# Will this change to a Trainium2 kernel pass its check?

The kernel runs 3 model parts in a row (bitnet, griffin, tinyllama) on the 8 cores of one Trainium2 chip. It is written with Tile and Bass and kept as a source tree under src/, which a build step joins into one file. The check builds it, runs it in the instruction-level simulator with the race detector on, and compares the outputs with a reference. The source before the change passes.

## The change

~~~diff
--- a/src/bitnet/blocks.py
+++ b/src/bitnet/blocks.py
@@ -1,5 +1,5 @@
 from concourse import bass
-from src.bitnet.config import FF_BLOCKS, FF_TAIL, KV_OWN, TOKENS
+from src.bitnet.config import KV_OWN, TOKENS
 from src.common.dims import CORES
 def size(g):
     return TOKENS[g][1]
@@ -22,13 +22,9 @@
     name, at = (("ex_a", 7680), ("ex_b", 6400), ("ex_b", 7680))[g]
     return k.ex.view(name, 2 * KV_OWN, at, rows=size(g))
 def mix_landing(k, g):
-    return k.ex.view("ex_a", 5 * size(g) // 2, 3 * CORES * TOKENS[g][0])
+    return k.ex.view("ex_a", 5 * size(g) // 2, CORES * part(g).start)
 def x2_landing(k, g):
     return k.ex.view("ex_b", 5 * size(g) // 2, CORES * part(g).start) if g < 2 else k.ex.view("ex_a", 5 * size(g) // 2, 7680)
-def hid_landing(k, g):
-    return k.ex.view("ex_a", FF_BLOCKS * size(g), FF_BLOCKS * CORES * TOKENS[g][0])
-def tail_landing(k, g):
-    return k.ex.view("ex_t", size(g), CORES * TOKENS[g][0], rows=FF_TAIL)
 def moving(every, g):
     s = inner(size(g))
     full = [(2 * r + j, every[:, r, s[j]]) for j in range(2) for r in range(CORES)]
--- a/src/bitnet/down.py
+++ b/src/bitnet/down.py
@@ -1,34 +1,34 @@
-from src.bitnet.blocks import hid_landing, mine, parts, size, tail_landing
+from src.bitnet.blocks import mix_landing, parts, size, whole
 from src.bitnet.config import FF_BLOCKS, TOKENS
 from src.common.dims import ALU, CORES, P
 from src.common.matmul import Turns, accumulate
-def pieces(k, g, ready=lambda: None):
+def project(k, g):
     nc, ar, n = k.nc, k.ar, size(g)
-    x2, y = parts(ar.sb("b_x2"), g), parts(ar.sb("b_y"), g)
-    hid, tail = hid_landing(k, g), tail_landing(k, g)
-    inner = [slice(i * n, (i + 1) * n) for i in range(FF_BLOCKS)]
-    def halved():
-        h, ht = ar.sb(f"b_hidh{g}"), ar.sb(f"b_hidth{g}")
-        for i, at in enumerate(inner):
-            nc.vector.tensor_copy(h[:, i], hid[:, :, at][:, :, mine(k, n)])
-        nc.vector.tensor_copy(ht[:], tail[:, :, mine(k, n)])
-        out = [(ar.sb("b_wdx")[:, r, i, :], h[:, i, r, :]) for i in range(FF_BLOCKS) for r in range(CORES)]
-        return out + [(ar.sb("b_wdtx")[:, r, :], ht[:, r, :]) for r in range(CORES)]
-    def full(j):
-        cols = slice(j * P, j * P + P)
-        out = [(ar.sb("b_wd")[:, r, i, cols], hid[:, r, at]) for i, at in enumerate(inner) for r in range(CORES)]
-        return out + [(ar.sb("b_wdt")[:, r, cols], tail[:, r, :]) for r in range(CORES)]
-    def block(j):
-        pairs = halved() if j == 2 else full(j)
-        ps = ar.bank("b_down2" if g == 2 else "b_down", j, (P, n if j < 2 else n // 2), k.f32)
-        accumulate(nc, ps[:], pairs)
-        nc.vector.tensor_tensor(y[j], ps[:], x2[j], ALU.add)
-        if j == 1:
-            ready()
-    return [lambda j=j: block(j) for j in range(3)]
-def group(k, g, ready=lambda: None):
-    for piece in pieces(k, g, ready):
-        piece()
+    hid, mine, per = ar.sb(f"b_hid{g}"), ar.sb(f"b_dpart{g}"), 512 // n
+    acts = [hid[:, i * n : (i + 1) * n] for i in range(FF_BLOCKS)] + [ar.sb(f"b_hidt{g}")[:]]
+    firsts = [*range(0, 16, per), 16]
+    def step(s):
+        first, count = firsts[s], min(per, 4) if s == len(firsts) - 1 else per
+        ps = ar.bank("b_down2" if g == 2 else "b_down", s, (P, per, n), k.f32)
+        for i in range(count):
+            cols = slice((first + i) * P, (first + i + 1) * P)
+            w = [ar.sb("b_wd")[:, c, cols] for c in range(FF_BLOCKS)] + [ar.sb("b_wdt")[:, cols]]
+            accumulate(nc, ps[:, i, :], list(zip(w, acts)))
+        copy = nc.scalar.copy if s % 2 else nc.vector.tensor_copy
+        if first < 16:
+            out = mine[:, first // 2 : (first + count) // 2, : 2 * n]
+            copy(out, ps[:, :count].rearrange("p (s j) t -> p s (j t)", j=2))
+            return
+        out = mine[:, :, 2 * n :].rearrange("p (h q) f -> p q h f", h=2)
+        copy(out, ps[:, :count].rearrange("p q (h f) -> p q h f", h=2))
+        k.ex.scatter(mix_landing(k, g), mine[:])
+    return [lambda s=s: step(s) for s in range(len(firsts))]
+def collect(k, g, ready=lambda: None):
+    ar, got = k.ar, mix_landing(k, g)
+    ps = ar.bank("b_sum", g, (P, 5 * size(g) // 2), k.f32)
+    accumulate(k.nc, ps[:], [(ar.sb("ident")[:], got[:, r, :]) for r in range(CORES)])
+    k.nc.vector.tensor_tensor(whole(k, "b_y", g), ps[:], whole(k, "b_x2", g), ALU.add)
+    ready()
 def rows(k):
     ar = k.ar
     turns = Turns(k.nc, ar, "b_rows")
--- a/src/bitnet/load.py
+++ b/src/bitnet/load.py
@@ -36,14 +36,8 @@
             out.append((t[:, :, i * FF_OWN : (i + 1) * FF_OWN], rows))
         return out
     return pieces
-def down(cols, tail):
-    def pieces(k, t):
-        w = k.ins["bitnet_w_down"].rearrange("(r f) n -> r f n", f=FF_OWN)
-        if tail:
-            return [(t[:], w[:, FF_BLOCKS * P :, :].rearrange("r p n -> p r n")[:, :, cols(k)])]
-        body = w[:, : FF_BLOCKS * P, :].rearrange("r (j p) n -> p r j n", p=P)
-        return [(t[:, r], body[:, r, :, cols(k)]) for r in range(CORES)]
-    return pieces
+def down(k, t):
+    return [(t[:], k.ins["bitnet_w_down"][: FF_BLOCKS * P].rearrange("(i p) n -> p i n", p=P))]
 LOADS = {
     **{f"b_x{b}_{i}": x_rows(b, i) for b in range(3) for i in range(2)}, "b_rope": rope,
     "b_wkv": lambda k, t: [(by_run(t[:, s]), in_runs(k.ins[f"bitnet_w_{n}"], slice(0, KV_OWN))) for s, n in enumerate("kv")],
@@ -52,7 +46,7 @@
     "b_xownb": lambda k, t: [(t[:], k.ins["bitnet_x"][256:T, own(k)])], "b_xext": x_extra,
     "b_wo": square("bitnet_w_o", own), "b_wox": square("bitnet_w_o", extra),
     "b_wgu0": up(0), "b_wgu1": up(1), "b_wgu2": up(2),
-    "b_wd": down(own, False), "b_wdt": down(own, True), "b_wdx": down(extra, False), "b_wdtx": down(extra, True),
+    "b_wd": down, "b_wdt": lambda k, t: [(t[:], k.ins["bitnet_w_down"][FF_BLOCKS * P :])],
 }
 def gains_in(k):
     t = k.ar.sb("b_ga")
--- a/src/bitnet/plan.py
+++ b/src/bitnet/plan.py
@@ -1,7 +1,7 @@
 from src.bitnet.config import CHUNKS, D, FF_BLOCKS, FF_OWN, FF_TAIL, HALF_T, KV_OWN, OWN, PIECES, RUN, T, TOKENS
 from src.common.arena import Item
 from src.common.dims import BF, CORES, F32, P
-from src.common.stages import B_ATTN, B_DOWN, B_IN, B_KV, B_OUT, B_Q, B_UP, G_OUT, G_PROJ, LOAD, T_OUT
+from src.common.stages import B_ATTN, B_DOWN, B_IN, B_KV, B_OUT, B_Q, B_UP, G_GATE, G_OUT, G_PROJ, LOAD, T_OUT
 ITEMS = [
     *(Item(f"b_x{b}_{i}", (m, s.stop - s.start), BF, LOAD, B_IN) for b, (_, m) in enumerate(TOKENS) for i, s in enumerate(PIECES)),
     Item("b_junk", (P, 3, D), BF, B_IN, B_IN),
@@ -33,10 +33,9 @@
     Item("b_wgu1", (P, 8, 2 * FF_OWN), BF, LOAD, G_PROJ),
     Item("b_wgu2", (P, 4, 2 * FF_OWN), BF, LOAD, G_PROJ),
     Item("b_wgut", (P, CHUNKS, P), BF, B_ATTN, G_PROJ),
-    Item("b_wd", (P, CORES, FF_BLOCKS, 256), BF, B_Q, G_OUT),
-    Item("b_wdx", (P, CORES, FF_BLOCKS, P), BF, B_OUT, G_OUT),
-    Item("b_wdt", (FF_TAIL, CORES, 256), BF, B_Q, G_OUT),
-    Item("b_wdtx", (FF_TAIL, CORES, P), BF, B_OUT, G_OUT),
+    Item("b_wd", (P, FF_BLOCKS, D), BF, B_Q, G_GATE),
+    Item("b_wdt", (FF_TAIL, D), BF, B_Q, G_GATE),
+    *(Item(f"b_dpart{g}", (P, CORES, 5 * n // 2), BF, G_PROJ if g == 2 else B_DOWN, G_OUT if g == 2 else B_DOWN) for g, (_, n) in enumerate(TOKENS)),
     Item("b_krot", (P, 3, 2, P), BF, B_Q, B_Q),
     Item("b_ktmp", (P, 3, 4, 2, 64), BF, B_Q, B_Q),
     Item("b_kT", (P, 2, T), BF, B_Q, B_ATTN),
@@ -49,8 +48,6 @@
     Item("b_soft", (P, 4), F32, B_ATTN, B_ATTN, 6),
     Item("b_mix", (P, OWN), BF, B_ATTN, B_UP),
     Item("b_mixh", (P, CHUNKS, HALF_T), BF, B_OUT, B_OUT),
-    *(Item(f"b_hidh{g}", (P, FF_BLOCKS, CORES, n // 2), BF, B_DOWN, G_OUT if g == 2 else B_DOWN) for g, (_, n) in enumerate(TOKENS)),
-    *(Item(f"b_hidth{g}", (FF_TAIL, CORES, n // 2), BF, B_DOWN, G_OUT if g == 2 else B_DOWN) for g, (_, n) in enumerate(TOKENS)),
     Item("b_x2", (P, OWN), F32, B_OUT, G_OUT),
     Item("b_x2g", (P, OWN), BF, B_OUT, B_UP),
     Item("b_sq", (P, OWN), BF, B_OUT, B_UP),
@@ -66,7 +63,7 @@
 BANKS = {
     "b_x": (0, 1, 2, 3), "b_stat": (4,), "b_tables": (5, 6), "b_kv": (7, 0, 1), "b_q": (2, 3, 7),
     "b_s": (0, 1), "b_turn": (2, 3), "b_mix": (4,),
-    "b_out": (6, 7, 5), "b_up": (0, 1, 2, 3, 6, 7), "b_tail": (5,), "b_down": (6, 7, 4),
-    "b_up2": (0, 1, 6, 7, 2, 3), "b_down2": (0, 7, 4), "b_rows": (4, 5),
+    "b_out": (6, 7, 5), "b_up": (0, 1, 2, 3, 6, 7), "b_tail": (5,), "b_down": (6, 7, 5),
+    "b_up2": (0, 1, 6, 7, 2, 3), "b_down2": (0, 7, 4), "b_sum": (2, 3, 4), "b_rows": (4, 5),
 }
 
--- a/src/bitnet/up.py
+++ b/src/bitnet/up.py
@@ -1,4 +1,4 @@
-from src.bitnet.blocks import hid_landing, moving, size, tail_landing, x2_landing
+from src.bitnet.blocks import moving, size, x2_landing
 from src.bitnet.out import rstd_spread, rstd_sum
 from src.bitnet.config import CHUNKS, FF_BLOCKS, FF_OWN, FF_TAIL
 from src.common.dims import ACT, ALU, P
@@ -34,8 +34,6 @@
             rstd_spread(k, g)
             leave(k, g, 0, held[0])
         leave(k, g, j, ps)
-        if j == FF_BLOCKS - 1:
-            send(k, g)
     return [lambda j=j: block(j) for j in range(FF_BLOCKS)] + [lambda: tail(k, g)]
 def group(k, g):
     for piece in pieces(k, g):
@@ -50,15 +48,11 @@
         hooks.get(n, lambda: None)()
     for j in range(FF_BLOCKS):
         leave(k, g, j, ps[j])
-    send(k, g)
     tail(k, g)
-def send(k, g):
-    k.marks[f"hid_{g}"] = k.ex.gather(hid_landing(k, g), k.ar.sb(f"b_hid{g}")[:])
 def tail(k, g):
     ps, out = k.ar.bank("b_tail", 0, (P, size(g)), k.f32), k.ar.sb(f"b_hidt{g}")
     accumulate(k.nc, ps[:], [(k.ar.sb("b_wgut")[:, c, :], a) for c, a in moving(x2_landing(k, g), g)])
     square_relu(k, g, out, out[:], ps, ps, FF_TAIL, 64)
-    k.ex.gather(tail_landing(k, g), out[:])
 def leave(k, g, j, ps):
     hid = k.ar.sb(f"b_hid{g}")
     square_relu(k, g, hid, hid[:, j * size(g) : (j + 1) * size(g)], ps[0], ps[1], P)
--- a/src/common/exchange.py
+++ b/src/common/exchange.py
@@ -2,7 +2,7 @@
 from src.common.dims import BF, CORES, F32, GROUPS, P
 from src.common.stages import LAST, LOAD
 SENDS, PERIODS = 40, 10
-BUFFERS = {"ex_a": (P, 9216, BF), "ex_b": (P, 9216, BF), "ex_t": (48, 2560, BF), "ex_p0": (CORES, 320, F32), "ex_p1": (CORES, 512, F32)}
+BUFFERS = {"ex_a": (P, 9216, BF), "ex_b": (P, 9216, BF), "ex_p0": (CORES, 320, F32), "ex_p1": (CORES, 512, F32)}
 ITEMS = [Item(n, (p, c), t, LOAD, LAST) for n, (p, c, t) in BUFFERS.items()]
 class Exchange:
     def __init__(self, tc, stack, arena):
--- a/src/griffin/plan.py
+++ b/src/griffin/plan.py
@@ -8,8 +8,8 @@
     Item("g_wr", (P, CHUNKS, 256), BF, B_UP, G_GATE),
     Item("g_wi", (P, CHUNKS, 256), BF, B_UP, G_GATE),
     Item("g_wo", (P, CHUNKS, 256), BF, B_UP, G_OUT),
-    Item("g_wg", (P, CHUNKS, FF_OWN), BF, G_GATE, G_UP),
-    Item("g_wm", (P, CHUNKS, FF_OWN), BF, G_GATE, G_UP),
+    Item("g_wg", (P, CHUNKS, FF_OWN), BF, B_DOWN, G_UP),
+    Item("g_wm", (P, CHUNKS, FF_OWN), BF, B_DOWN, G_UP),
     Item("g_wd", (P, FF_BLOCKS, D), BF, G_OUT, G_DOWN),
     Item("g_col", (P, 32), F32, B_UP, G_DOWN),
     Item("g_xg", (P, OWN), BF, B_UP, G_PROJ),
--- a/src/main.py
+++ b/src/main.py
@@ -20,7 +20,7 @@
     return {
         **{f"bitnet_w_{w}": (None, EIGHT) for w in ("k", "v", "gate", "up")},
         **{f"griffin_{w}": (None, EIGHT) for w in ("taps", "w_y", "w_u", "w_r", "w_i", "w_o", "w_mgate", "w_mup")},
-        "griffin_w_mdown": (EIGHT, None),
+        **{w: (EIGHT, None) for w in ("bitnet_w_down", "griffin_w_mdown")},
         **{f"griffin_{v}": (EIGHT,) for v in ("g_a", "b_y", "b_u", "rate", "b_r", "b_i", "b_o", "g_m")},
         "tinyllama_g_a": (EIGHT,),
         "tinyllama_w_o": (None, EIGHT),
--- a/src/schedule.py
+++ b/src/schedule.py
@@ -81,42 +81,44 @@
     k.cols.turn("rows1", "b_s")
     k.nc.gpsimd.memset(k.ar.sb("b_wgut")[:], 0.0)
     out.run(k)
-    k.stream.run("b_wgu1", "b_wgu2", "b_wd", "b_wdt", "b_wdx", "b_wdtx", after="mix")
+    k.stream.run("b_wgu1", "b_wgu2", "b_wd", "b_wdt", after="mix")
     up.pack_tails(k, 0)
     up.by_chunk(k, 0, {1: last_squares, 7: first_norm, 13: first_spread})
     k.cols.turn("rows", "b_s")
     g_tables(k)
     k.stream.run("g_wu", "g_wy", "g_wr", "g_wi", "g_wo")
     up.group(k, 1)
+    out.rstd_sum(k, 2)
+    for g in range(2):
+        for step in down.project(k, g):
+            step()
     k.ex.period()
-    out.rstd_sum(k, 2)
+    out.rstd_spread(k, 2)
     weave = Weave()
     weave.add(up.pieces(k, 2, early=True))
+    k.stream.run("g_wm", "g_wg")
     for h in range(2):
-        down.group(k, h, lambda: enter.ready(k, h))
-        if h == 0:
-            out.rstd_spread(k, 2)
-            weave.fill(2)
+        weave.fill(2)
+        down.collect(k, h, lambda: enter.ready(k, h))
         enter.squares(k, h)
     k.ex.period()
     k.nc.scalar.preload_act_table(ACT.Gelu_apprx_tanh)
     return weave
 def griffin(k, weave):
+    weave.add([*down.project(k, 2), lambda: down.collect(k, 2)])
     proj.run(k, 0)
     weave.fill(1)
     proj.run(k, 1)
     k.nc.scalar.preload_act_table(ACT.Exp)
-    weave.fill(1)
+    weave.fill(2)
     k.ex.period()
-    k.stream.run("g_wm", "g_wg", after="u_1")
     for h in range(2):
         gates.run(k, h)
     k.ex.period()
     t_tables(k)
-    weave.add(down.pieces(k, 2))
     for h in range(2):
         g_out.run(k, h)
-        weave.fill(2)
+        weave.fill(1)
     k.stream.run("g_wd", "t_k", "t_wk1", "t_wv", "t_wq", after="x2b_1")
     down.rows(k)
     for h in range(2):
~~~

## Review

The change replaces gathers of hidden activations by local partial products, a scatter and a sum. First question: what does src/common/exchange.py do for scatter, gather and period, and which semaphores does it use?

~~~text
$ cat -n src/common/exchange.py | sed -n '1,80p'
1	from src.common.arena import Item
2	from src.common.dims import BF, CORES, F32, GROUPS, P
3	from src.common.stages import LAST, LOAD
4	SENDS, PERIODS = 40, 10
5	BUFFERS = {"ex_a": (P, 9216, BF), "ex_b": (P, 9216, BF), "ex_t": (48, 2560, BF), "ex_p0": (CORES, 320, F32), "ex_p1": (CORES, 512, F32)}
6	ITEMS = [Item(n, (p, c), t, LOAD, LAST) for n, (p, c, t) in BUFFERS.items()]
7	class Exchange:
8	    def __init__(self, tc, stack, arena):
9	        self.tc, self.scope, self.ar = tc, stack, arena
10	        self.bufs = [arena.sb(n)[:] for n in BUFFERS]
11	        self.sources, self.count, self.before = [], 0, None
12	    def claim(self, buf):
13	        self.bufs.append(buf)
14	    def open(self):
15	        self.cc = self.scope.enter_context(self.tc.collective(replica_groups=GROUPS, shared_outs=self.bufs, sems=SENDS + PERIODS))
16	        self.free, self.slots = list(self.cc.sems[:SENDS]), list(self.cc.sems[SENDS:])
17	        self.slot = self.slots.pop(0)
18	    def view(self, name, width, at=0, rows=None):
19	        buf = self.ar.sb(name)
20	        n = buf.shape[0] if rows is None else rows
21	        return buf[:n, at : at + CORES * width].rearrange("p (r f) -> p r f", r=CORES)
22	    def _send(self, every, mine, tracked=False, **pattern):
23	        sem, local = self.free.pop(0), None if tracked else self.slot
24	        inc = self.cc.remote_dma_broadcast_einops(every, mine, remote_sem=sem, local_sem=local, **pattern)
25	        sent = self.cc.last_trigger
26	        if not tracked:
27	            self.count += self.tc.nc.gpsimd.remote_dma_broadcast_local_sem_inc
28	            self.sources.append(mine)
29	        self.cc.wait_inc(sem, inc, acquire=[every])
30	        return sent
31	    def _settle(self, period):
32	        slot, count, sources = period
33	        self.cc.wait_inc(slot, count, acquire_for_writing=sources, block_collective=True)
34	    def period(self):
35	        if self.before:
36	            self._settle(self.before)
37	        self.before = (self.slot, self.count, self.sources)
38	        self.slot, self.count, self.sources = self.slots.pop(0), 0, []
39	    def close(self):
40	        self._settle(self.before)
41	        self._settle((self.slot, self.count, self.sources))
42	    def gather(self, every, mine, tracked=False):
43	        return self._send(every, mine, tracked, repeat="R p f -> S p R f")
44	    def scatter(self, every, mine):
45	        return self._send(every, mine, rearrange="R p S f -> S p R f")
46	    def stack(self, every, mine):
47	        return self._send(every, mine, repeat="R p f -> S (R p) f")
~~~

src/common/exchange.py lines 22 to 38 show one remote semaphore for each send, and a period settled one period late by a collective wait at line 33. This look asks which ranges of ex_a and ex_b every landing in src/bitnet/blocks.py covers.

~~~text
$ cat -n src/bitnet/blocks.py | sed -n '1,50p'
1	from concourse import bass
2	from src.bitnet.config import FF_BLOCKS, FF_TAIL, KV_OWN, TOKENS
3	from src.common.dims import CORES
4	def size(g):
5	    return TOKENS[g][1]
6	def span(g):
7	    a, n = TOKENS[g]
8	    return slice(a, a + n)
9	def halves(g):
10	    a, n = TOKENS[g]
11	    return slice(a // 2, (a + n) // 2)
12	def part(g):
13	    a, n = TOKENS[g]
14	    return slice(5 * a // 2, 5 * (a + n) // 2)
15	def inner(n):
16	    return slice(0, n), slice(n, 2 * n), slice(2 * n, 5 * n // 2)
17	def whole(k, name, g):
18	    return k.ar.sb(name)[:, part(g)]
19	def parts(own, g):
20	    return [own[:, part(g)][:, s] for s in inner(size(g))]
21	def kv_landing(k, g):
22	    name, at = (("ex_a", 7680), ("ex_b", 6400), ("ex_b", 7680))[g]
23	    return k.ex.view(name, 2 * KV_OWN, at, rows=size(g))
24	def mix_landing(k, g):
25	    return k.ex.view("ex_a", 5 * size(g) // 2, 3 * CORES * TOKENS[g][0])
26	def x2_landing(k, g):
27	    return k.ex.view("ex_b", 5 * size(g) // 2, CORES * part(g).start) if g < 2 else k.ex.view("ex_a", 5 * size(g) // 2, 7680)
28	def hid_landing(k, g):
29	    return k.ex.view("ex_a", FF_BLOCKS * size(g), FF_BLOCKS * CORES * TOKENS[g][0])
30	def tail_landing(k, g):
31	    return k.ex.view("ex_t", size(g), CORES * TOKENS[g][0], rows=FF_TAIL)
32	def moving(every, g):
33	    s = inner(size(g))
34	    full = [(2 * r + j, every[:, r, s[j]]) for j in range(2) for r in range(CORES)]
35	    return full + [(16 + q, every[:, q::4, s[2]]) for q in range(4)]
36	def mine(k, n, engine=None):
37	    return bass.ds(k.core(engine or k.nc.vector).half * (n // 2), n // 2)
38	def half_moving(k, every, g, t):
39	    n, copy = size(g), k.nc.vector.tensor_copy
40	    s = inner(n)
41	    for j in range(2):
42	        copy(t[:, j:16:2, :], every[:, :, s[j]][:, :, mine(k, n)])
43	    extra = every.rearrange("p (h q) f -> p h q f", h=2)[:, bass.ds(k.core(k.nc.vector).half, 1), :, s[2]]
44	    copy(t[:, 16:, :], extra.squeeze(1))
45	    return [(c, t[:, c, :]) for cs in (range(0, 16, 2), range(1, 16, 2), range(16, 20)) for c in cs]
~~~

This look asks in which order src/schedule.py runs the kernel from line 80 to its end, and where its periods stand.

~~~text
$ cat -n src/schedule.py | sed -n '80,159p'
80	    norm_in.residual(k)
81	    k.cols.turn("rows1", "b_s")
82	    k.nc.gpsimd.memset(k.ar.sb("b_wgut")[:], 0.0)
83	    out.run(k)
84	    k.stream.run("b_wgu1", "b_wgu2", "b_wd", "b_wdt", "b_wdx", "b_wdtx", after="mix")
85	    up.pack_tails(k, 0)
86	    up.by_chunk(k, 0, {1: last_squares, 7: first_norm, 13: first_spread})
87	    k.cols.turn("rows", "b_s")
88	    g_tables(k)
89	    k.stream.run("g_wu", "g_wy", "g_wr", "g_wi", "g_wo")
90	    up.group(k, 1)
91	    k.ex.period()
92	    out.rstd_sum(k, 2)
93	    weave = Weave()
94	    weave.add(up.pieces(k, 2, early=True))
95	    for h in range(2):
96	        down.group(k, h, lambda: enter.ready(k, h))
97	        if h == 0:
98	            out.rstd_spread(k, 2)
99	            weave.fill(2)
100	        enter.squares(k, h)
101	    k.ex.period()
102	    k.nc.scalar.preload_act_table(ACT.Gelu_apprx_tanh)
103	    return weave
104	def griffin(k, weave):
105	    proj.run(k, 0)
106	    weave.fill(1)
107	    proj.run(k, 1)
108	    k.nc.scalar.preload_act_table(ACT.Exp)
109	    weave.fill(1)
110	    k.ex.period()
111	    k.stream.run("g_wm", "g_wg", after="u_1")
112	    for h in range(2):
113	        gates.run(k, h)
114	    k.ex.period()
115	    t_tables(k)
116	    weave.add(down.pieces(k, 2))
117	    for h in range(2):
118	        g_out.run(k, h)
119	        weave.fill(2)
120	    k.stream.run("g_wd", "t_k", "t_wk1", "t_wv", "t_wq", after="x2b_1")
121	    down.rows(k)
122	    for h in range(2):
123	        g_up.run(k, h)
124	        if h == 0:
125	            k.ex.period()
126	        if h == 1:
127	            down.send(k)
128	        g_down.project(k, h)
129	    k.ex.period()
130	    t_load.double_keys(k)
131	    g_down.collect(k, 0, lambda k, j: None)
132	    g_down.rows(k, 0)
133	    cache.turn_keys(k, range(6))
134	    g_down.collect(k, 1, t_enter.ready)
135	    cache.turn_keys(k, range(6, 12))
136	    k.stream.run("t_v", "t_wo", after="y1")
137	    k.sinks[0].store(k.outs[0])
138	    k.nc.scalar.preload_act_table(ACT.Exp)
139	def tinyllama(k):
140	    t_enter.mine(k)
141	    t_qkv.run(k)
142	    g_down.rows(k, 1)
143	    g_down.send(k)
144	    k.sinks[1].store(k.outs[1])
145	    t_attend.run(k)
146	    t_out.send_mix(k)
147	    t_out.project(k)
148	    k.ex.close()
149	    t_out.finish(k)
150	def run(k):
151	    with k.tc.manual_schedule():
152	        griffin(k, bitnet(k))
153	        tinyllama(k)
~~~

This look asks what sizes, stages and banks src/bitnet/plan.py gives to the tensors that the change moves.

~~~text
$ cat -n src/bitnet/plan.py | sed -n '1,75p'
1	from src.bitnet.config import CHUNKS, D, FF_BLOCKS, FF_OWN, FF_TAIL, HALF_T, KV_OWN, OWN, PIECES, RUN, T, TOKENS
2	from src.common.arena import Item
3	from src.common.dims import BF, CORES, F32, P
4	from src.common.stages import B_ATTN, B_DOWN, B_IN, B_KV, B_OUT, B_Q, B_UP, G_OUT, G_PROJ, LOAD, T_OUT
5	ITEMS = [
6	    *(Item(f"b_x{b}_{i}", (m, s.stop - s.start), BF, LOAD, B_IN) for b, (_, m) in enumerate(TOKENS) for i, s in enumerate(PIECES)),
7	    Item("b_junk", (P, 3, D), BF, B_IN, B_IN),
8	    Item("b_wkv", (P, 2, CHUNKS, KV_OWN), BF, LOAD, B_KV),
9	    Item("b_ga", (CHUNKS // RUN, RUN * P), BF, LOAD, B_IN),
10	    Item("b_ga32", (P, CHUNKS), F32, LOAD, B_IN),
11	    Item("b_kvrow", (P, 3, 2, KV_OWN), BF, B_KV, B_ATTN),
12	    Item("b_kvall", (P, 3, 2, 640), BF, B_Q, B_Q),
13	    Item("b_kv", (P, 3, 2, 2, P), BF, B_Q, B_ATTN),
14	    Item("b_xown", (P, 2, 256), BF, LOAD, B_ATTN),
15	    Item("b_xownb", (64, 256), BF, LOAD, B_ATTN),
16	    Item("b_xext", (64, 3, P), BF, LOAD, B_ATTN),
17	    Item("b_xT", (P, CHUNKS, T), BF, B_IN, B_ATTN),
18	    Item("b_xres", (P, OWN), F32, B_IN, B_OUT),
19	    Item("b_stat", (P, 16), F32, LOAD, B_DOWN),
20	    Item("b_rope", (P, 2, 3, 64), BF, LOAD, B_Q),
21	    Item("b_rstd", (P, T), F32, B_IN, B_Q),
22	    Item("b_cosq", (P, T), F32, B_IN, B_ATTN),
23	    Item("b_sinq", (P, T), F32, B_IN, B_ATTN),
24	    Item("b_xTh", (P, CHUNKS, HALF_T), BF, B_KV, B_Q),
25	    Item("b_cosx", (P, HALF_T), F32, B_Q, B_Q),
26	    Item("b_sinx", (P, HALF_T), F32, B_Q, B_Q),
27	    Item("b_turn", (P, T), BF, B_Q, B_ATTN, 6),
28	    Item("b_wq", (P, CHUNKS, 256), BF, LOAD, B_Q),
29	    Item("b_wqx", (P, CHUNKS, P), BF, LOAD, B_ATTN),
30	    Item("b_wo", (P, CHUNKS, 256), BF, LOAD, B_OUT),
31	    Item("b_wox", (P, CHUNKS, P), BF, LOAD, B_OUT),
32	    Item("b_wgu0", (P, 8, 2 * FF_OWN), BF, LOAD, G_PROJ),
33	    Item("b_wgu1", (P, 8, 2 * FF_OWN), BF, LOAD, G_PROJ),
34	    Item("b_wgu2", (P, 4, 2 * FF_OWN), BF, LOAD, G_PROJ),
35	    Item("b_wgut", (P, CHUNKS, P), BF, B_ATTN, G_PROJ),
36	    Item("b_wd", (P, CORES, FF_BLOCKS, 256), BF, B_Q, G_OUT),
37	    Item("b_wdx", (P, CORES, FF_BLOCKS, P), BF, B_OUT, G_OUT),
38	    Item("b_wdt", (FF_TAIL, CORES, 256), BF, B_Q, G_OUT),
39	    Item("b_wdtx", (FF_TAIL, CORES, P), BF, B_OUT, G_OUT),
40	    Item("b_krot", (P, 3, 2, P), BF, B_Q, B_Q),
41	    Item("b_ktmp", (P, 3, 4, 2, 64), BF, B_Q, B_Q),
42	    Item("b_kT", (P, 2, T), BF, B_Q, B_ATTN),
43	    Item("b_qT", (P, 2, T), BF, B_Q, B_ATTN),
44	    Item("b_qx", (P, HALF_T), BF, B_Q, B_ATTN),
45	    Item("b_masks", (64, 2, 192), BF, LOAD, B_IN),
46	    Item("b_maskx", (64, 192), BF, LOAD, B_ATTN),
47	    Item("b_p", (P, T), BF, B_ATTN, B_ATTN, 6),
48	    Item("b_pT", (P, 3, P), BF, B_ATTN, B_ATTN, 3),
49	    Item("b_soft", (P, 4), F32, B_ATTN, B_ATTN, 6),
50	    Item("b_mix", (P, OWN), BF, B_ATTN, B_UP),
51	    Item("b_mixh", (P, CHUNKS, HALF_T), BF, B_OUT, B_OUT),
52	    *(Item(f"b_hidh{g}", (P, FF_BLOCKS, CORES, n // 2), BF, B_DOWN, G_OUT if g == 2 else B_DOWN) for g, (_, n) in enumerate(TOKENS)),
53	    *(Item(f"b_hidth{g}", (FF_TAIL, CORES, n // 2), BF, B_DOWN, G_OUT if g == 2 else B_DOWN) for g, (_, n) in enumerate(TOKENS)),
54	    Item("b_x2", (P, OWN), F32, B_OUT, G_OUT),
55	    Item("b_x2g", (P, OWN), BF, B_OUT, B_UP),
56	    Item("b_sq", (P, OWN), BF, B_OUT, B_UP),
57	    Item("b_part", (1, T), F32, B_OUT, B_UP),
58	    *(Item(f"b_rstd2_{g}", (P, n), F32, B_UP, G_PROJ if g == 2 else B_UP) for g, (_, n) in enumerate(TOKENS)),
59	    Item("b_act", (P, 3, P), F32, B_UP, G_PROJ, 3),
60	    *(Item(f"b_hid{g}", (P, FF_BLOCKS * n), BF, B_UP, G_OUT if g == 2 else B_DOWN) for g, (_, n) in enumerate(TOKENS)),
61	    *(Item(f"b_hidt{g}", (FF_TAIL, n), BF, B_UP, G_OUT if g == 2 else B_DOWN) for g, (_, n) in enumerate(TOKENS)),
62	    Item("b_y", (P, OWN), BF, B_UP, G_OUT),
63	    Item("b_yrow", (P, 3, 256), BF, B_DOWN, T_OUT),
64	    Item("b_yrowx", (64, 3, P), BF, B_DOWN, T_OUT),
65	]
66	BANKS = {
67	    "b_x": (0, 1, 2, 3), "b_stat": (4,), "b_tables": (5, 6), "b_kv": (7, 0, 1), "b_q": (2, 3, 7),
68	    "b_s": (0, 1), "b_turn": (2, 3), "b_mix": (4,),
69	    "b_out": (6, 7, 5), "b_up": (0, 1, 2, 3, 6, 7), "b_tail": (5,), "b_down": (6, 7, 4),
70	    "b_up2": (0, 1, 6, 7, 2, 3), "b_down2": (0, 7, 4), "b_rows": (4, 5),
71	}
~~~

The looks gave the landings at src/bitnet/blocks.py lines 21 to 31, the order in src/schedule.py lines 80 to 153 and the stages in src/bitnet/plan.py. Hazards: reuse of ex_a across cores, shared SBUF bytes after the new stages, banks 5 and 2 to 4, sources reused before their period settles, send order against weave steps. What constants fix the sizes?

~~~text
$ cat -n src/bitnet/config.py | sed -n '1,16p'
1	T, D = 320, 2560
2	CHUNKS = D // 128
3	RUN = 4
4	PIECES = (slice(0, 1024), slice(1024, D))
5	HEAD = 128
6	TOKENS = ((0, 128), (128, 128), (256, 64))
7	HALF_T = T // 2
8	SCALE = 0.088388348
9	EPS = 1e-6
10	OWN = 2 * T + HALF_T
11	KV_OWN = 80
12	FF = 3456
13	FF_OWN = FF // 8
14	FF_BLOCKS = FF_OWN // 128
15	FF_TAIL = FF_OWN - 128 * FF_BLOCKS
16	NEXT_T, NEXT_D = 256, 2048
~~~

This look asks how src/common/arena.py places items by stage, and what happens to two items whose stages do or do not overlap, and how banks rotate.

~~~text
$ cat -n src/common/arena.py | sed -n '1,59p'
1	from dataclasses import dataclass
2	from src.common.dims import row_bytes
3	SBUF_BYTES = 206 * 1024
4	BANK_BYTES = 2048
5	BANKS = 8
6	ALIGN = 64
7	@dataclass(frozen=True)
8	class Item:
9	    name: str
10	    shape: tuple
11	    dtype: object
12	    first: int
13	    last: int
14	    copies: int = 1
15	    def one(self):
16	        return -(-row_bytes(self.shape, self.dtype) // ALIGN) * ALIGN
17	    def bytes(self):
18	        return self.one() * self.copies
19	def pack(items):
20	    placed, offsets = [], {}
21	    for it in sorted(items, key=lambda i: (-i.bytes(), i.first, i.name)):
22	        live = sorted((o, o + n) for o, n, a, b in placed if a <= it.last and it.first <= b)
23	        at = 0
24	        for lo, hi in live:
25	            if lo - at >= it.bytes():
26	                break
27	            at = max(at, hi)
28	        assert at + it.bytes() <= SBUF_BYTES, f"arena: no room for {it.name} at {at}, {it.bytes()} bytes"
29	        assert it.name not in offsets, f"arena: {it.name} is listed twice"
30	        offsets[it.name] = at
31	        placed.append((at, it.bytes(), it.first, it.last))
32	    return offsets
33	class Arena:
34	    def __init__(self, tc, stack, items, banks):
35	        self.items = {it.name: it for it in items}
36	        self.offsets = pack(items)
37	        self.pool = stack.enter_context(tc.sbuf_pool(name="arena", bufs=1))
38	        self.banks = stack.enter_context(tc.psum_pool(name="banks", bufs=1))
39	        self.plan = banks
40	        self.tiles, self.turn, self.made = {}, {}, 0
41	    def _tile(self, it, copy):
42	        self.made += 1
43	        tag = f"{it.name}_{self.made}"
44	        return self.pool.tile(list(it.shape), it.dtype, name=tag, tag=tag, offset=self.offsets[it.name] + copy * it.one())
45	    def sb(self, name):
46	        if name not in self.tiles:
47	            self.tiles[name] = self._tile(self.items[name], 0)
48	        return self.tiles[name]
49	    def next(self, name):
50	        it = self.items[name]
51	        n = self.turn.get(name, 0)
52	        self.turn[name] = n + 1
53	        return self._tile(it, n % it.copies)
54	    def bank(self, name, i, shape, dtype):
55	        k = self.plan[name][i % len(self.plan[name])]
56	        assert k * BANK_BYTES + row_bytes(shape, dtype) <= BANKS * BANK_BYTES, shape
57	        self.made += 1
58	        tag = f"bank{k}_{self.made}"
59	        return self.banks.tile(list(shape), dtype, name=tag, tag=tag, offset=k * BANK_BYTES)
~~~

This look asks what an unfilled weave does, how many pieces fill takes, and whether leftover pieces are dropped, as src/common/weave.py decides.

~~~text
$ cat -n src/common/weave.py | sed -n '1,16p'
1	class Weave:
2	    def __init__(self):
3	        self.todo = []
4	    def add(self, pieces):
5	        self.todo += pieces
6	    def fill(self, n=1):
7	        for piece in self.todo[:n]:
8	            piece()
9	        self.todo = self.todo[n:]
10	    def rest(self):
11	        self.fill(len(self.todo))
12	def in_steps(steps, n):
13	    for t in range(n + len(steps) - 1):
14	        for s, step in enumerate(steps):
15	            if 0 <= t - s < n:
16	                step(t - s)
~~~

This look asks which stages, sizes and banks src/griffin/plan.py gives, since the change moves g_wg and g_wm to stage B_DOWN.

~~~text
$ cat -n src/griffin/plan.py | sed -n '1,43p'
1	from src.common.arena import Item
2	from src.common.dims import BF, CORES, F32, P
3	from src.common.stages import B_DOWN, B_UP, G_DOWN, G_GATE, G_OUT, G_PROJ, G_UP, T_OUT
4	from src.griffin.config import CHUNKS, D, FF_BLOCKS, FF_OWN, OWN, OWN_H, T, TAPS, TH
5	ITEMS = [
6	    Item("g_wu", (P, CHUNKS, 256), BF, B_UP, G_PROJ),
7	    Item("g_wy", (P, CHUNKS, 256), BF, B_UP, G_PROJ),
8	    Item("g_wr", (P, CHUNKS, 256), BF, B_UP, G_GATE),
9	    Item("g_wi", (P, CHUNKS, 256), BF, B_UP, G_GATE),
10	    Item("g_wo", (P, CHUNKS, 256), BF, B_UP, G_OUT),
11	    Item("g_wg", (P, CHUNKS, FF_OWN), BF, G_GATE, G_UP),
12	    Item("g_wm", (P, CHUNKS, FF_OWN), BF, G_GATE, G_UP),
13	    Item("g_wd", (P, FF_BLOCKS, D), BF, G_OUT, G_DOWN),
14	    Item("g_col", (P, 32), F32, B_UP, G_DOWN),
15	    Item("g_xg", (P, OWN), BF, B_UP, G_PROJ),
16	    Item("g_sq", (P, OWN), BF, B_UP, G_OUT),
17	    Item("g_part", (1, 2 * T), F32, B_UP, G_DOWN),
18	    Item("g_rstd", (P, T), F32, G_PROJ, G_PROJ),
19	    Item("g_rstd0", (P, TH), F32, G_UP, G_UP),
20	    Item("g_rstd1", (P, TH), F32, G_UP, G_UP),
21	    Item("g_diag", (P, TAPS, 2, P), BF, B_UP, G_PROJ),
22	    Item("g_pad", (P, 2, T + TAPS - 1), BF, B_UP, G_PROJ),
23	    Item("g_tmp", (P, TH), F32, G_PROJ, G_UP, 8),
24	    Item("g_side", (P, 2, T), F32, G_PROJ, G_GATE),
25	    Item("g_u", (P, 2, T), F32, G_PROJ, G_GATE),
26	    Item("g_ub", (P, OWN), BF, G_PROJ, G_GATE),
27	    Item("g_gate", (P, 6, 2, TH), F32, G_GATE, G_GATE, 2),
28	    Item("g_trail", (P, 2, T), F32, G_GATE, G_GATE),
29	    Item("g_mix", (P, OWN), BF, G_GATE, G_UP),
30	    Item("g_x2", (P, OWN), F32, G_OUT, G_DOWN),
31	    Item("g_x2g", (P, OWN), BF, G_OUT, G_DOWN),
32	    Item("g_part0", (P, CORES, OWN_H), BF, G_UP, T_OUT),
33	    Item("g_part1", (P, CORES, OWN_H), BF, G_UP, T_OUT),
34	    Item("g_hid0", (P, FF_BLOCKS * TH), BF, G_UP, G_DOWN),
35	    Item("g_hid1", (P, FF_BLOCKS * TH), BF, G_UP, G_DOWN),
36	    Item("g_y", (P, OWN), BF, G_DOWN, T_OUT),
37	    Item("g_yrow", (P, 2, 256), BF, G_DOWN, T_OUT),
38	]
39	BANKS = {
40	    "g_stat": (5,), "g_conv": (5, 1), "g_proj0": (0, 1, 2, 3), "g_proj1": (4, 6, 7, 0),
41	    "g_gates0": (0, 1, 6, 7), "g_gates1": (2, 3, 4, 0), "g_out0": (1, 6), "g_out1": (2, 3),
42	    "g_up0": (0, 1, 2, 3), "g_up1": (4, 6, 7, 0), "g_down0": (1, 2), "g_down1": (3, 5), "g_sum": (0, 4, 6, 7), "g_rows": (4,),
43	}
~~~

The looks show FF_OWN is 432, src/common/arena.py lines 19 to 32 pack by size and stage, and g_wg and g_wm now begin at B_DOWN with no wait on u_1. So placement must be worked out. In what order does src/common/stages.py list the stages, so that lifetimes can be compared?

~~~text
$ cat -n src/common/stages.py | sed -n '1,2p'
1	LOAD, B_IN, B_KV, B_Q, B_ATTN, B_OUT, B_UP, B_DOWN, G_PROJ, G_GATE, G_OUT, G_UP, G_DOWN, T_QKV, T_ATTN, T_OUT = range(16)
2	LAST = T_OUT
~~~

This look asks what src/bitnet/out.py sends, when, and from which source tiles.

~~~text
$ cat -n src/bitnet/out.py | sed -n '1,42p'
1	from src.bitnet.blocks import halves, half_moving, mine, mix_landing, moving, parts, size, span, whole, x2_landing
2	from src.bitnet.config import D, EPS
3	from src.common import norms
4	from src.common.dims import ACT, ALU, P
5	from src.common.matmul import accumulate
6	def group(k, g, between=lambda: None):
7	    nc, ar, n = k.nc, k.ar, size(g)
8	    x2, x2g, sq, res = (parts(ar.sb(name), g) for name in ("b_x2", "b_x2g", "b_sq", "b_xres"))
9	    every = mix_landing(k, g)
10	    acts, own = moving(every, g), half_moving(k, every, g, ar.sb("b_mixh")[:, :, halves(g)])
11	    for j in range(3):
12	        w = ar.sb("b_wo")[:, :, j * P : j * P + P] if j < 2 else ar.sb("b_wox")
13	        ps = ar.bank("b_out", j, (P, n if j < 2 else n // 2), k.f32)
14	        accumulate(nc, ps[:], [(w[:, c, :], a) for c, a in (acts if j < 2 else own)])
15	        nc.vector.tensor_tensor(x2[j], ps[:], res[j], ALU.add)
16	        nc.vector.tensor_scalar(x2g[j], x2[j], k.cols.col("b_gm", j), None, ALU.mult)
17	        if j == 2:
18	            k.marks[f"x2_{g}"] = k.ex.gather(x2_landing(k, g), whole(k, "b_x2g", g))
19	        nc.scalar.activation(sq[j], x2[j], ACT.Square)
20	        if j == 0:
21	            between()
22	def squares(k, g):
23	    nc, ar, n = k.nc, k.ar, size(g)
24	    sq = parts(ar.sb("b_sq"), g)
25	    ps = ar.bank("b_stat", 0, (1, 3 * n // 2), k.f32)
26	    one, out = ar.sb("ones")[:, :1], ar.sb("b_part")[:, span(g)]
27	    accumulate(nc, ps[:, :n], [(one, sq[j]) for j in range(2)])
28	    accumulate(nc, ps[:, n:], [(one, sq[2])])
29	    nc.vector.tensor_copy(out, ps[:, :n])
30	    half = out[:, mine(k, n)]
31	    nc.vector.tensor_tensor(half, half, ps[:, n:], ALU.add)
32	    k.ex.stack(ar.sb("ex_p0")[:, span(g)], out)
33	def run(k):
34	    group(k, 0)
35	    group(k, 1, lambda: squares(k, 0))
36	    group(k, 2, lambda: squares(k, 1))
37	def rstd_sum(k, g):
38	    ar, at = k.ar, 6 + g
39	    norms.rstd_sum(k.nc, ar, [ar.sb("ex_p0")[:, span(g)]], ar.sb("b_stat")[:, at : at + 1], size(g), D, EPS, "b_stat")
40	def rstd_spread(k, g):
41	    ar, at = k.ar, 6 + g
42	    norms.rstd_spread(k.nc, ar, ar.sb(f"b_rstd2_{g}"), ar.sb("b_stat")[:, at : at + 1], size(g), "b_stat")
~~~

src/bitnet/out.py lines 18 and 32 send from b_x2g and b_part, both ending at B_UP, while the moved period settles them after the projections write b_dpart0 and b_dpart1. This look asks what lib/concourse says of acquire_for_writing, block_collective and wait_inc, which decide when a send source may be overwritten.

~~~text
$ grep -rnE 'acquire_for_writing|block_collective|def wait_inc' lib/concourse
(library or docs, not printed)
~~~

lib/concourse/tile.py lines 607 to 806 hold the rules. This look asks what the description of a collective says of sources before the settling wait.

~~~text
$ cat -n lib/concourse/tile.py | sed -n '605,684p'
(library or docs, not printed)
~~~

lib/concourse/tile.py lines 632 to 655 say that Tile does not track the completion of a send with local_sem=, and leave it to the kernel to announce it by a wait that names the sources in acquire_for_writing. A writer on a source's bytes that is traced before that wait may thus be unordered against the send's reading. Placement of b_dpart0 and b_dpart1 against b_x2g and b_part decides. Packed by src/common/arena.py, b_dpart0 and b_dpart1 come to 170752 to 180992, while b_x2g and b_part come below 53248 under g_wg, whose load follows the settling period. That closes the early writer. Open are the numeric tolerance, never read, and src/common/norms.py. Does the changed kernel pass the check?

## Verdict

1. The change shards w_down by rows, scatters bf16 partial products and sums eight of them. Chunks 2r and 2r+1, and extra 16+q for half h, match blocks.py lines 34, 35 and 43.
2. Landings: groups take ex_a 0 to 2560, 2560 to 5120 and 5120 to 6400; kv and x2_2 start at 7680. Each core's scatter needs every core's x2, which follows its mix reads (out.py lines 9 to 18).
3. Sources: the period that settles b_x2g and b_part (out.py lines 18 and 32) now follows the writes of b_dpart0 and b_dpart1. This weighs most. Packing by arena.py lines 19 to 32 puts b_dpart at 170752 to 180992 and these sources below 53248, under g_wg, loaded after that period. b_dpart0 and b_dpart1 settle at the period ending bitnet, before G_PROJ tiles.
4. Room: the packing ends near 210400 of 210944 bytes, by hand.
5. Weave: four up pieces meet two fills of 2; three projection steps and collect meet 1, 2 and 1, the projection steps before gates, where b_wd's stage ends.
6. Banks 6, 7, 5 hold 2048 bytes each. The period count stays as it was.
7. Open: rounding tolerance and norms.py; both likely harmless.

Forecast: passes.

## The check

~~~text
tile_stack_bitnet_griffin_tinyllama.py: 45 modules, 1761 lines
Relative error of output 0 in the simulator: 5.510e-03
Relative error of output 1 in the simulator: 7.090e-03
Relative error of output 2 in the simulator: 7.158e-03
1 passed
~~~

## What the pass rests on

The check passed, with relative errors below 7.2e-03. The choice that weighs most is the period before the g_wm and g_wg loads, which settles b_x2g and b_part. If the settling wait is traced after a load on the same bytes, does the documentation foretell a tile-slot deadlock or an unordered write?

~~~text
$ grep -rnE 'tile slot|released? (after|when|once)|last use|manual_schedule|overlapping tiles|offset=' docs/trainium-docs/programming-models/02-tile.md
(library or docs, not printed)
~~~

This look asks where the changed src/schedule.py has its periods and loads.

~~~text
$ grep -rnE 'ex\.period|stream\.run|rstd_spread|step\(\)|weave\.(add|fill)' src/schedule.py
23:    stream.run(*(f"b_x{b}_{i}" for i in range(2) for b in range(3)), "b_wkv")
29:    stream.run("b_wqx", "b_wq", "b_rope", "b_wo", "b_wox", "b_wgu0", "b_xown", "b_xownb", "b_xext")
48:    k.ex.period()
66:        k.ex.period()
71:        out.rstd_spread(k, 0)
79:    k.ex.period()
84:    k.stream.run("b_wgu1", "b_wgu2", "b_wd", "b_wdt", after="mix")
89:    k.stream.run("g_wu", "g_wy", "g_wr", "g_wi", "g_wo")
94:            step()
95:    k.ex.period()
96:    out.rstd_spread(k, 2)
98:    weave.add(up.pieces(k, 2, early=True))
99:    k.stream.run("g_wm", "g_wg")
101:        weave.fill(2)
104:    k.ex.period()
108:    weave.add([*down.project(k, 2), lambda: down.collect(k, 2)])
110:    weave.fill(1)
113:    weave.fill(2)
114:    k.ex.period()
117:    k.ex.period()
121:        weave.fill(1)
122:    k.stream.run("g_wd", "t_k", "t_wk1", "t_wv", "t_wq", after="x2b_1")
127:            k.ex.period()
131:    k.ex.period()
138:    k.stream.run("t_v", "t_wo", after="y1")
~~~

Line 48 of the page, on tiles placed with offset=, says that the first write of such a tile is held until the tiles written before it on the same bytes are used for the last time, so a moved settling wait may merely be waited for. The arrival wait of the scatter is sharper. Does collect race when that wait names the source instead of the landing?

Line 29 of src/common/exchange.py makes later accesses of the landing wait for the peers' sends. The changed kernel sums eight partial products in down.collect straight out of mix_landing, so this wait orders the peers' scatter writes before the tensor engine's matmuls. With acquire naming the source b_dpart instead, for scatters, the source gains a wait that it does not need and the landing loses its own. The first collect should then read ex_a with nothing between it and the writes of the peers, and the race detector should stop the run.

~~~diff
--- a/src/common/exchange.py
+++ b/src/common/exchange.py
@@ -26,7 +26,7 @@
         if not tracked:
             self.count += self.tc.nc.gpsimd.remote_dma_broadcast_local_sem_inc
             self.sources.append(mine)
-        self.cc.wait_inc(sem, inc, acquire=[every])
+        self.cc.wait_inc(sem, inc, acquire=[mine if "rearrange" in pattern else every])
         return sent
     def _settle(self, period):
         slot, count, sources = period
~~~

Likely a data race: the simulator's race detector should report RaceCondition on ex_a, between a remote write of the scatter for group 0 or 1 and a matmul read in down.collect through accumulate in src/common/matmul.py.

~~~text
tile_stack_bitnet_griffin_tinyllama.py: 45 modules, 1761 lines
E   concourse.bass_interp.WorkerRaceCondition: Worker process crashed during simulation: 1 (exit code 1), 2 (exit code 1), 3 (exit code 1), 4 (exit code 1), 5 (exit code 1), 6 (exit code 1), 7 (exit code 1), 8 (exit code 1)
E   Worker 1 raised bass_rust.RaceCondition: Multi-core race on ex_a_1_100: prior op issued by core 0, current op issued by core 0 (detected on core 0)
E   READ(ex_a_1_100) without proper synchronization with prior op WRITE(ex_a_1_100) that updates collective_12_88 to 2, but this READ only waited on collective_12_88 >= 0.
E   Prior Instruction I-1778 :  PL RemoteDMABroadcastHostgenTriggerAnt wait:S[Activation_88]>=53 out=[dt.bfloat16@ex_a_1_100_set:[[9216, 128], [1, 2560]]] in=[dt.bfloat16@b_dpart0_213_1687_set:[[2560, 128], [1, 2560]]] contiguous_bytes=640 remote_sem=129 remote_sem_name=collective_12_88 local_sem_update=SyncUpdate(sync_type='semaphore', id=160, ant_name='collective_43_88', update_mode='sem-add-imm', update_value=16, update_reg=None) src_stride_d=640 src_stride_i=262144 src_stride_j=0 dst_stride_s=640 dst_stride_i=262144 dst_stride_j=0 dim_i=128 dim_j=1 dst_shared=False cce=0 cce_dtype=0 replica_group_size=8 port_peer_only=False  layer=timed_kernel
E   Current Instruction I-2014 :  PE Matmult out=[dt.float32@bank2_236_2013_set:[[320, 128], [1, 320]]] in=[dt.bfloat16@ex_a_1_100_set:[[9216, 128], [1, 320]], dt.bfloat16@ident_10_126_set:[[128, 128], [1, 128]]] start_tensor_calc=True stop_tensor_calc=False tile_size=(128, 128) tile_position=(0, 0) ldweights=False  layer=timed_kernel
E   Prior WRITE AP: PhysicalAccessPattern(ap=[[9216, 128], [1, 320]], offset=0, dtype=dt.bfloat16, dynamic_ap_info=None, memref='ex_a_1_100', memsetref='ex_a_1_100_set', shape_register=None, bass_ap=None)
E   Current READ AP: PhysicalAccessPattern(ap=[[9216, 128], [1, 320]], offset=0, dtype=dt.bfloat16, dynamic_ap_info=None, memref='ex_a_1_100', memsetref='ex_a_1_100_set', shape_register=None, bass_ap=None)
E   Shadow view of prior WRITE:607
E   Shadow view of current READ:607
E   Prior Instruction Traceback:
E     File "test_sim_stack_bitnet_griffin_tinyllama.py", line 1161, in test_tile_stack_bitnet_griffin_tinyllama
E       _rtest()
E     File "test_sim_stack_bitnet_griffin_tinyllama.py", line 867, in test_tile_stack_bitnet_griffin_tinyllama
E       _ret = tile_stack_bitnet_griffin_tinyllama_kernel(tc, ins, outs)
E     File "src/main.py:34, in tile_stack_bitnet_griffin_tinyllama_kernel
E       schedule__run(common_kit__Kit(tc, stack, ins, outs, arena, {**bitnet_load__LOADS, **griffin_load__LOADS, **tinyllama_load__LOADS}))
E     File "src/schedule.py:154, in schedule__run
E       schedule__griffin(k, schedule__bitnet(k))
E     File "src/schedule.py:94, in schedule__bitnet
E       step()
E     File "src/bitnet/down.py:25, in <lambda>
E       return [lambda s=s: step(s) for s in range(len(firsts))]
E     File "src/bitnet/down.py:24, in step
E       k.ex.scatter(bitnet_blocks__mix_landing(k, g), mine[:])
E     File "src/common/exchange.py:45, in scatter
E       return self._send(every, mine, rearrange="R p S f -> S p R f")
E     File "src/common/exchange.py:24, in _send
E       inc = self.cc.remote_dma_broadcast_einops(every, mine, remote_sem=sem, local_sem=local, **pattern)
E     File "concourse/tile.py", line 989, in remote_dma_broadcast_einops
E     File "concourse/bass.py", line 830, in remote_dma_broadcast_einops
E   Current Instruction Traceback:
E     File "test_sim_stack_bitnet_griffin_tinyllama.py", line 1161, in test_tile_stack_bitnet_griffin_tinyllama
E       _rtest()
E     File "test_sim_stack_bitnet_griffin_tinyllama.py", line 867, in test_tile_stack_bitnet_griffin_tinyllama
E       _ret = tile_stack_bitnet_griffin_tinyllama_kernel(tc, ins, outs)
E     File "src/main.py:34, in tile_stack_bitnet_griffin_tinyllama_kernel
E       schedule__run(common_kit__Kit(tc, stack, ins, outs, arena, {**bitnet_load__LOADS, **griffin_load__LOADS, **tinyllama_load__LOADS}))
E     File "src/schedule.py:154, in schedule__run
...
E     File "src/common/matmul.py:7, in add
E       self.nc.tensor.matmul(self.out, lhsT, rhs, start=self.done == 0, stop=self.done == self.n - 1)
E   caused by RuntimeError: in instruction I-2014: OpDebugInfo(OpDebugInfoData { op_name: None, tensorizer_id: None, filename: Some("tile_stack_bitnet_griffin_tinyllama.py"), lineno: Some(642), bass_funcname: Some("common_matmul__Sum.add"), kernel_name: Some("test_tile_stack_bitnet_griffin_tinyllama:timed_kernel"), 
E   (The other workers' errors are in this exception's `raised`, and on stderr.)
1 failed
~~~

## Why

In the changed kernel, down.project in src/bitnet/down.py scatters b_dpart into mix_landing, a part of ex_a, and down.collect sums the eight blocks there. Line 29 of src/common/exchange.py announces the arrivals with acquire=[every], the landing. With the source named instead for scatters, the run ended in RaceCondition: on core 0, a matmul read ex_a with only collective_12_88 >= 0 awaited, after the group 0 scatter's write, which updates it to 2. That patch altered every scatter, and the report concerns group 0. No run isolates the moved period, the SBUF placement, the banks or the reuse of ex_a across cores; the pass shows only that they held together. In these runs, the kernel passed where the arrival wait of each send in exchange.py named the landing, and raced where a scatter's wait named its source.

Read before the verdict: src/common/exchange.py:1-80, src/bitnet/blocks.py:1-50, src/schedule.py:80-159, src/bitnet/plan.py:1-75, src/bitnet/config.py:1-16, src/common/arena.py:1-59, src/common/weave.py:1-16, src/griffin/plan.py:1-43, src/common/stages.py:1-2, src/bitnet/out.py:1-42, lib/concourse/tile.py:605-684.
